# Will this change to a Trainium2 kernel pass its check?

The kernel runs 3 model parts in a row (unet, rnnt, qwen05) on the 8 cores of one Trainium2 chip. It is written with Tile and Bass and kept as a source tree under src/, which a build step joins into one file. The check builds it, runs it in the instruction-level simulator with the race detector on, and compares the outputs with a reference. The source before the change passes.

## The change

~~~diff
--- a/src/qwen05/norm.py
+++ b/src/qwen05/norm.py
@@ -66,6 +66,11 @@
             s.finished(s.dve, done, h.cols)
     for h in p.halves:
         send(k, h)
+    sem = k.x.cc.sems[3 + 0].sem
+    with order.section(k, pool=[k.c.scratch]) as s:
+        for x in range(34, 50, 2):
+            k.nc.gpsimd.wait_ge(sem, x)
+        s.pool.up(k.nc.gpsimd.memset(k.c.scratch[:], 0.0))
 def rows_out(k, p, rows):
     k.x.gather([(cf.OUT, p.out1[t][:], rows[16 * t : 16 * t + 16, :]) for t in range(4)], "R s c -> S (R s) c")
 
~~~

## Review

The diff adds a section at the end of a function in src/qwen05/norm.py that waits on k.x.cc.sems[3] on gpsimd for values 34 to 48 and then clears k.c.scratch. This look reads norm.py around the hunk: which function is it, what does send do, and where does scratch already occur?

~~~text
$ cat -n src/qwen05/norm.py | sed -n '1,76p'
1	from concourse import mybir
2	from src.common import order
3	from src.common import roots
4	from src.common import turn
5	from src.qwen05 import config as cf
6	ALU, ACTF = mybir.AluOpType, mybir.ActivationFunctionType
7	class Norm:
8	    def __init__(self, k, p, h, gain, bank):
9	        self.k, self.p, self.h, self.gain, self.bank = k, p, h, gain, bank
10	    def uses(self):
11	        k, h, psum = self.k, self.h, self.k.arena.over(self.bank)
12	        return dict(pe=[h.h, k.c.ident, *psum], act=[h.bank, h.sq, h.norm, h.h], dve=[h.bank, h.norm, h.h, self.p.cols, *psum], pool=[h.norm, k.c.neg_half])
13	    def step(self, s, step):
14	        v, h, n = self.k.nc.vector, self.h, self.h.norm
15	        if step == 0:
16	            s.act.wait(s.pe, s.pe.n)
17	            s.dve.wait(s.act, s.act.up(self.k.nc.scalar.activation(
18	                out=h.sq[h.span, :], in_=h.both, func=ACTF.Square, scale=cf.C**-0.5, accum_out=n[h.span, 0:1])))
19	            for b in range(2):
20	                s.dve.up(v.tensor_copy(n[h.rows[b], 1:2], n[h.rows[1 - b], 0:1]))
21	            s.dve.own()
22	            s.pool.wait(s.dve, s.dve.up(v.tensor_scalar(
23	                out=n[h.span, 2:3], in0=n[h.span, 0:1], scalar1=n[h.span, 1:2], scalar2=cf.EPS, op0=ALU.add, op1=ALU.add)))
24	            self.rooted = roots.inverse(self.k, s, n[h.span, 3:4], n[h.span, 2:3], h.span.start)
25	        elif step == 1:
26	            s.dve.wait(s.pool, self.rooted)
27	            s.act.wait(s.pool, self.rooted)
28	            scale = [n[rows, 3:4] for rows in h.rows]
29	            self.scaled = [(s.dve, s.dve.up(v.tensor_scalar_mul(h.h[:, 0 : cf.WIDE], h.x[0], scale[0])))]
30	            self.scaled.append((s.act, s.act.up(self.k.nc.scalar.activation(out=h.h[:, cf.WIDE :], in_=h.x[1], func=ACTF.Copy, scale=scale[1]))))
31	        elif step == 2:
32	            for line, count in self.scaled:
33	                s.pe.wait(line, count)
34	            ps = self.k.arena.banks(self.bank)
35	            s.dve.wait(s.pe, s.pe.up(turn.blocks(self.k, ps, [h.h[:, t * 128 : t * 128 + 128] for t in range(cf.KT)], cf.ROWS)))
36	            ps = turn.view(ps, 128, cf.KT * cf.ROWS).rearrange("p (k s) -> p k s", s=cf.ROWS)
37	            gain = self.p.gains[:, self.gain, :].unsqueeze(2).broadcast_to([128, cf.KT, cf.ROWS])
38	            s.finished(s.dve, s.dve.up(v.tensor_tensor(out=h.cols[:], in0=ps, in1=gain, op=ALU.mult)), h.cols)
39	    def send(self):
40	        send(self.k, self.h)
41	def send(k, h, hold=False):
42	    k.x.gather([(h.lane + cf.ROW, h.ht[:].rearrange("p r k s -> p r (k s)"), h.cols[:].rearrange("p k s -> p (k s)"))], "R p f -> S p R f", hold)
43	def first(k, p, rows, work):
44	    nc, v, n, twice = k.nc, k.nc.vector, work.w, slice(0, cf.C - cf.FIRST)
45	    psum = k.arena.over(2)
46	    pe = [rows, work.scaled, k.c.ident, *psum, *k.arena.over(cf.X)]
47	    with order.section(k, dict(pool=[n]), act=[rows, work.sq, n], pe=pe, dve=[rows, work.sq, work.scaled, n, p.cols, *psum], pool=[n, k.c.neg_half]) as s:
48	        s.act.up(nc.scalar.activation(out=work.sq[:, twice.stop :], in_=rows[:, twice.stop :], func=ACTF.Square, scale=cf.C**-0.5, accum_out=n[:, 0:1]))
49	        s.dve.up(v.scalar_tensor_tensor(out=work.sq[:, twice], in0=rows[:, twice], scalar=2.0 / cf.C, in1=rows[:, twice], op0=ALU.mult, op1=ALU.mult, accum_out=n[:, 1:2]))
50	        s.dve.wait(s.act, s.act.n)
51	        s.dve.own()
52	        s.pool.wait(s.dve, s.dve.up(v.tensor_scalar(out=n[:, 2:3], in0=n[:, 0:1], scalar1=n[:, 1:2], scalar2=cf.EPS, op0=ALU.add, op1=ALU.add)))
53	        for h in p.halves:
54	            mine = k.c.ident[0:64, 32 * h.g : 32 * h.g + 32]
55	            for b, at, part in ((0, 0, slice(0, cf.WIDE)), (1, 0, slice(cf.WIDE, cf.FIRST)), (1, cf.FIRST - cf.WIDE, twice)):
56	                out = h.x[b][:, at : at + part.stop - part.start]
57	                s.pe.up(nc.tensor.matmul(out, lhsT=mine, rhs=rows[:, part], start=at == 0, stop=True, skip_group_check=True))
58	        s.dve.wait(s.pool, roots.inverse(k, s, n[:, 3:4], n[:, 2:3]))
59	        s.pe.wait(s.dve, s.dve.up(v.tensor_scalar_mul(work.scaled[:], rows[:], n[:, 3:4])))
60	        s.dve.wait(s.pe, s.pe.up(turn.blocks(k, k.arena.banks(2), [work.scaled[:, t * 128 : t * 128 + 128] for t in range(cf.FIRST // 128)], 64)))
61	        ps = turn.view(k.arena.banks(2), 128, cf.FIRST // 2).rearrange("p (k s) -> p k s", s=64)
62	        for h in p.halves:
63	            for lo, hi in ((0, 5), (5, 7)):
64	                gain = p.gains[:, 0, lo:hi].unsqueeze(2).broadcast_to([128, hi - lo, cf.ROWS])
65	                done = s.dve.up(v.tensor_tensor(out=h.cols[:, lo:hi, :], in0=ps[:, 0 : hi - lo, 32 * h.g : 32 * h.g + 32], in1=gain, op=ALU.mult))
66	            s.finished(s.dve, done, h.cols)
67	    for h in p.halves:
68	        send(k, h)
69	def rows_out(k, p, rows):
70	    k.x.gather([(cf.OUT, p.out1[t][:], rows[16 * t : 16 * t + 16, :]) for t in range(4)], "R s c -> S (R s) c")
~~~

The hunk extends first, whose last lines 67-68 send both halves through send, lines 41-42, to k.x.gather with lane h.lane + cf.ROW. The gather is named there, so this look opens src/common/exchange.py, likely its home: how does gather pick a semaphore, what increments it, and what waits on it?

~~~text
$ cat -n src/common/exchange.py | sed -n '1,80p'
1	from contextlib import contextmanager
2	GROUPS = [list(range(8))]
3	RING, LANES = 3, 11
4	class Exchange:
5	    def __init__(self, k):
6	        self.k, self.rounds = k, []
7	    @contextmanager
8	    def open(self, outs):
9	        with self.k.tc.collective(replica_groups=GROUPS, shared_outs=[t[:] for t in outs], sems=RING + LANES) as self.cc:
10	            yield
11	            for i in range(max(0, len(self.rounds) - RING), len(self.rounds)):
12	                self.read(i)
13	    def read(self, i):
14	        sources = self.rounds[i]
15	        count = self.k.nc.gpsimd.remote_dma_broadcast_local_sem_inc * len(sources)
16	        self.cc.wait_inc(self.cc.sems[i % RING], count, acquire_for_writing=sources, block_collective=True)
17	    def gather(self, moves, pattern, hold=False):
18	        self.round(moves, hold, repeat=pattern)
19	    def scatter(self, moves, pattern):
20	        self.round(moves, rearrange=pattern)
21	    def round(self, moves, hold=False, **pattern):
22	        n, lanes = len(self.rounds), {}
23	        if n >= RING:
24	            self.read(n - RING)
25	        self.rounds.append([src for _, _, src in moves])
26	        for lane, dst, src in moves:
27	            sem, into = self.cc.sems[RING + lane], lanes.setdefault(lane, [0, []])
28	            into[0] += self.cc.remote_dma_broadcast_einops(dst, src, remote_sem=sem, local_sem=self.cc.sems[n % RING], **pattern)
29	            into[1].append(dst)
30	        self.last = lanes
31	        if hold is not None:
32	            self.arrive(hold)
33	    def arrive(self, hold):
34	        for lane, (count, dsts) in self.last.items():
35	            self.cc.wait_inc(self.cc.sems[RING + lane], count, acquire=dsts, block_collective=hold)
~~~

Lines 23-35 show that sems[RING + lane] is the remote semaphore, raised by the broadcast and awaited by wait_inc, and sems[n % RING] the local one; sems[3] is therefore lane 0. Hazards to settle: the count never reached, a count met by another increment, a clear or reset unordered with the wait, gpsimd order blocking sends, and scratch overwritten under a reader. Which moves use lane 0?

~~~text
$ grep -rnE '\blane\b|\bROW\b|cf\.OUT|\bOUT\b|gather\(|scatter\(|arrive\(|scratch|wait_ge|send\(|first\(|hold' src
src/qwen05/down.py:28:    def send(self):
src/qwen05/down.py:31:            self.k.x.scatter([(h.lane + cf.PART + i, h.parts[i][:], h.part[i][:])], "R (S s) c -> S (R s) c")
src/qwen05/norm.py:39:    def send(self):
src/qwen05/norm.py:40:        send(self.k, self.h)
src/qwen05/norm.py:41:def send(k, h, hold=False):
src/qwen05/norm.py:42:    k.x.gather([(h.lane + cf.ROW, h.ht[:].rearrange("p r k s -> p r (k s)"), h.cols[:].rearrange("p k s -> p (k s)"))], "R p f -> S p R f", hold)
src/qwen05/norm.py:43:def first(k, p, rows, work):
src/qwen05/norm.py:68:        send(k, h)
src/qwen05/norm.py:70:    k.x.gather([(cf.OUT, p.out1[t][:], rows[16 * t : 16 * t + 16, :]) for t in range(4)], "R s c -> S (R s) c")
src/qwen05/config.py:15:ROW, MIX, PART, LANES = 0, 1, 2, 4
src/qwen05/config.py:16:OUT = 8
src/qwen05/plan.py:13:        self.g, self.tiles, self.lane = g, (2 * g, 2 * g + 1), cf.LANES * g
src/qwen05/plan.py:21:        self.ht = first(name("ht"), [128, 8, cf.KT, cf.ROWS], BF16)
src/qwen05/fold.py:21:    def send(self):
src/qwen05/fold.py:25:                self.k.x.gather([(h.lane + (cf.ROW, cf.MIX)[i], h.slots[i][:], self.rows[16 * i : 16 * i + 16, :])], "R s c -> S (R s) c")
src/qwen05/up.py:40:    def send(self):
src/qwen05/up.py:42:            self.norm.send()
src/qwen05/heads.py:39:    def send(self):
src/qwen05/heads.py:42:            self.norm.send()
src/qwen05/heads.py:43:        k.x.scatter([(h.lane + cf.MIX, h.mixes[16 * t : 16 * t + 16, :, :], h.mix[t][:]) for t in (1, 0)], "R (S s) d -> S s R d")
src/schedule.py:22:            send(unet_load.second(k, u) + [by_sp] + rnnt_load.w_in(k, r, 1, 2))
src/schedule.py:23:            beside(values + rnnt_load.first(k, r))
src/schedule.py:28:            send(rnnt_load.w_in(k, r, 2, 3))
src/schedule.py:31:            send(rnnt_load.w_back(k, r) + unet_load.fourth(k, u) + rnnt_load.w_in(k, r, 3, 5))
src/schedule.py:34:            send(rnnt_load.w_o(k, r))
src/schedule.py:46:            send(qwen_load.up(k, w[0], 0))
src/schedule.py:48:            unet_layer.send(k, u)
src/schedule.py:50:            send(qwen_load.down(k, w[0], 0) + qwen_load.projections(k, w[1], 1))
src/schedule.py:52:            send(qwen_load.gate(k, w[1], 1))
src/schedule.py:54:            send(qwen_load.mixed(k, w[1], 1, 0) + qwen_load.mixed(k, w[1], 1, 1))
src/schedule.py:56:            send(qwen_load.up(k, w[1], 1))
src/schedule.py:60:            send(qwen_load.down(k, w[1], 1))
src/schedule.py:63:        send(unet_load.first(k, u) + rnnt_load.w_in(k, r, 0, 1))
src/schedule.py:70:        send(rnnt_load.up(k, r) + rnnt_load.down(k, r), gates)
src/schedule.py:73:        send(qwen_load.mixed(k, w[0], 0, 0) + qwen_load.projections(k, w[0], 0) + qwen_load.mixed(k, w[0], 0, 1) + qwen_load.gate(k, w[0], 0), gates)
src/schedule.py:77:        qwen_norm.first(k, q, r.yrows, r)
src/common/stream.py:31:    def send(self, groups, gates=()):
src/common/stream.py:42:                    self.queue.wait_ge(self.gate, gate)
src/common/stream.py:47:                    self.queue.wait_ge(sem, counts[sem])
src/common/stream.py:58:                self.other.wait_ge(self.gate, self.opened + self.early)
(72 lines in all)
~~~

plan.py line 13 gives lane = cf.LANES * g and config.py line 15 ROW = 0, so half 0 sends on lane 0, half 1 on lane 4; up.py, heads.py and fold.py reuse lanes of this form. That list was cut at 40 of 72 lines. Where are scratch and k.x.cc defined or used, and who else touches sems or waits on gpsimd?

~~~text
$ grep -rnE 'scratch|\.cc\b|\.sems\b|gpsimd\.wait_ge|neg_half|Exchange' src
src/qwen05/norm.py:12:        return dict(pe=[h.h, k.c.ident, *psum], act=[h.bank, h.sq, h.norm, h.h], dve=[h.bank, h.norm, h.h, self.p.cols, *psum], pool=[h.norm, k.c.neg_half])
src/qwen05/norm.py:47:    with order.section(k, dict(pool=[n]), act=[rows, work.sq, n], pe=pe, dve=[rows, work.sq, work.scaled, n, p.cols, *psum], pool=[n, k.c.neg_half]) as s:
src/common/roots.py:3:    return s.pool.up(k.nc.gpsimd.tensor_tensor(out=out, in0=x, in1=k.c.neg_half[at : at + x.shape[0], :], op=mybir.AluOpType.pow))
src/common/consts.py:10:        self.neg_half = put("neg_half", [128, 1], F32)
src/common/consts.py:11:        self.centers, self.scratch = put("centers", [80, 80], F32), put("scratch", [1, 8], F32)
src/common/consts.py:17:        g.memset(self.neg_half[:], -0.5)
src/common/exchange.py:4:class Exchange:
src/common/exchange.py:9:        with self.k.tc.collective(replica_groups=GROUPS, shared_outs=[t[:] for t in outs], sems=RING + LANES) as self.cc:
src/common/exchange.py:16:        self.cc.wait_inc(self.cc.sems[i % RING], count, acquire_for_writing=sources, block_collective=True)
src/common/exchange.py:27:            sem, into = self.cc.sems[RING + lane], lanes.setdefault(lane, [0, []])
src/common/exchange.py:28:            into[0] += self.cc.remote_dma_broadcast_einops(dst, src, remote_sem=sem, local_sem=self.cc.sems[n % RING], **pattern)
src/common/exchange.py:35:            self.cc.wait_inc(self.cc.sems[RING + lane], count, acquire=dsts, block_collective=hold)
src/common/kernel.py:14:        self.x = exchange.Exchange(self)
src/common/kernel.py:21:        with order.section(self, pool=[self.c.scratch]) as s:
src/common/kernel.py:22:            self.nc.sync.wait_ge(s.pool.sem, s.pool.up(self.nc.gpsimd.memset(self.c.scratch[:], 0.0)))
src/rnnt/project.py:29:    return dict(pe=[p.w_o, p.trail, pair], act=[pair, p.w, p.hn], dve=[pair, p.stats, p.mv, p.w, p.hn], pool=[p.w, k.c.neg_half])
src/unet/norms.py:24:    return order.section(k, dict(act=[h], pool=[p.w]), pe=[*small, *turned], dve=[*small, *source], pool=[p.w, k.c.neg_half], act=[p.w, *source])
~~~

In the library, wait_inc and collective hold the rule for a semaphore's waits. This look lists where lib/concourse defines them: which engine waits?

~~~text
$ grep -rnE 'def (wait_inc|collective|remote_dma_broadcast_einops|wait_ge|remote_dma_broadcast)|remote_dma_broadcast_local_sem_inc|block_collective' lib/concourse
(library or docs, not printed)
~~~

Scratch sits in consts.py line 11, and kernel.py lines 21-22 clear it. In the library, tile.py lines 607-806 hold the rules of wait_inc; its matched lines say that, without block_collective, the marker of a wait on a slot executes nothing itself. With hold=False from send, where does the wait of lane 0 go?

~~~text
$ cat -n lib/concourse/tile.py | sed -n '727,806p'
(library or docs, not printed)
~~~

The wait of send with hold=False executes nothing on Pool, while readers of the acquired tiles wait for the arrivals. The new waits are raw and name thresholds 34 to 48, so the increments of lane 0 per send decide. bass.py lines 811-855 hold remote_dma_broadcast_einops, found above: by how much does each peer raise the semaphore?

~~~text
$ cat -n lib/concourse/bass.py | sed -n '811,856p'
(library or docs, not printed)
~~~

Lines 811-846 only pass the call on and do not show the increment. Still open are the amount, the base, and the number of lane 0 sends before first. The earlier list of senders was cut, so this look takes calls on Exchange methods in src/, with the callers of first: which rounds use lane 0 before first at schedule.py line 77?

~~~text
$ grep -rnE '\.x\.|\.(gather|scatter|arrive)\(|\.x\b.*Exchange|norm\.first|norm\.send|norms?\.send|priority|Norm\(|LANES' src
src/qwen05/down.py:31:            self.k.x.scatter([(h.lane + cf.PART + i, h.parts[i][:], h.part[i][:])], "R (S s) c -> S (R s) c")
src/qwen05/norm.py:42:    k.x.gather([(h.lane + cf.ROW, h.ht[:].rearrange("p r k s -> p r (k s)"), h.cols[:].rearrange("p k s -> p (k s)"))], "R p f -> S p R f", hold)
src/qwen05/norm.py:70:    k.x.gather([(cf.OUT, p.out1[t][:], rows[16 * t : 16 * t + 16, :]) for t in range(4)], "R s c -> S (R s) c")
src/qwen05/config.py:15:ROW, MIX, PART, LANES = 0, 1, 2, 4
src/qwen05/layer.py:27:            joined(k, Fold(k, p, b), Heads(k, p, a, w, Norm(k, p, b, 2, BANK)))
src/qwen05/layer.py:31:        joined(k, Mixed(k, a, w), Heads(k, p, b, w, Norm(k, p, a, 2 * i + 1, BANK)))
src/qwen05/layer.py:37:        joined(k, Mixed(k, b, w), Up(k, p, a, w, LAST, Norm(k, p, b, 2 * i + 1, BANK)), Down(k, a, w))
src/qwen05/layer.py:41:        joined(k, Fold(k, p, a, last=i == 1), Up(k, p, b, w, LAST, None if i else Norm(k, p, a, 2, BANK)), Table(k, "Exp"), Down(k, b, w))
src/qwen05/plan.py:13:        self.g, self.tiles, self.lane = g, (2 * g, 2 * g + 1), cf.LANES * g
src/qwen05/fold.py:25:                self.k.x.gather([(h.lane + (cf.ROW, cf.MIX)[i], h.slots[i][:], self.rows[16 * i : 16 * i + 16, :])], "R s c -> S (R s) c")
src/qwen05/up.py:42:            self.norm.send()
src/qwen05/heads.py:42:            self.norm.send()
src/qwen05/heads.py:43:        k.x.scatter([(h.lane + cf.MIX, h.mixes[16 * t : 16 * t + 16, :, :], h.mix[t][:]) for t in (1, 0)], "R (S s) d -> S s R d")
src/schedule.py:62:    with tc.manual_schedule(), k.x.open(u.shared + q.shared):
src/schedule.py:77:        qwen_norm.first(k, q, r.yrows, r)
src/common/exchange.py:3:RING, LANES = 3, 11
src/common/exchange.py:9:        with self.k.tc.collective(replica_groups=GROUPS, shared_outs=[t[:] for t in outs], sems=RING + LANES) as self.cc:
src/common/exchange.py:32:            self.arrive(hold)
src/common/kernel.py:14:        self.x = exchange.Exchange(self)
src/unet/leave.py:31:    k.x.gather([(cf.ROWS, p.slots[:], p.yout[:])], "R t c -> S t R c")
src/unet/heads.py:22:    k.x.scatter([(cf.MIX, p.mixes[16 * t : 16 * t + 16, :, :], p.mix[t][:]) for t in range(6)], "R (S s) d -> S s R d")
src/unet/norms.py:18:    k.x.gather([(cf.KT * x + t, out[:], p.h[x][t :: cf.KT, 0 : cf.T]) for t, out in enumerate(p.every[x])], "R p t -> S (R p) t")
src/unet/norms.py:59:    k.x.scatter([(cf.RESID, p.resid_d[:, :], p.res[:])], "R c S t -> S (R c) t")
~~~

The grep printed another user of lane 0: unet/norms.py line 18 gathers on lane KT * x + t, which is 0 for x = t = 0. schedule.py line 62 opens manual_schedule, so trace order likely holds on each engine. This look reads the schedule: which UNet gathers are traced before first at line 77, and what follows it?

~~~text
$ cat -n src/schedule.py | sed -n '33,92p'
33	            k.stream.early = 1
34	            send(rnnt_load.w_o(k, r))
35	            k.stream.early = 0
36	    def ahead():
37	        calls = rnnt_layer.ahead(k, r)
38	        qwen_tables.angles(k, q)
39	        gates.append(k.stream.opened)
40	        return calls, [r.w_back, r.state0, *k.arena.over(4)]
41	    def in_qwen(i, stage):
42	        if stage == "start":
43	            fill.run(k, k.arena.pairs[2], r.w_in, qwen_config.FILL)
44	        elif i == 0 and stage == "project b":
45	            qwen_norm.rows_out(k, q, r.yrows)
46	            send(qwen_load.up(k, w[0], 0))
47	        elif i == 0 and stage == "heads b":
48	            unet_layer.send(k, u)
49	        elif i == 0 and stage == "up a":
50	            send(qwen_load.down(k, w[0], 0) + qwen_load.projections(k, w[1], 1))
51	        elif i == 0 and stage == "up b":
52	            send(qwen_load.gate(k, w[1], 1))
53	        elif i == 1 and stage == "project a":
54	            send(qwen_load.mixed(k, w[1], 1, 0) + qwen_load.mixed(k, w[1], 1, 1))
55	        elif i == 1 and stage == "project b":
56	            send(qwen_load.up(k, w[1], 1))
57	            k.rows(1, enumerate(q.out1))
58	            k.store(0, u.slots, range(3))
59	        elif i == 1 and stage == "up a":
60	            send(qwen_load.down(k, w[1], 1))
61	            k.store(0, u.slots, range(3, 6))
62	    with tc.manual_schedule(), k.x.open(u.shared + q.shared):
63	        send(unet_load.first(k, u) + rnnt_load.w_in(k, r, 0, 1))
64	        beside(unet_load.rows(k, u)[1])
65	        by_sp, alike, values = unet_load.third(k, u)
66	        beside(alike)
67	        k.table("Silu")
68	        gates = []
69	        unet_layer.run(k, u, in_unet, ahead)
70	        send(rnnt_load.up(k, r) + rnnt_load.down(k, r), gates)
71	        k.table("Sigmoid")
72	        gates = rnnt_layer.steps(k, r, u.y, u.yrows, u.yout)
73	        send(qwen_load.mixed(k, w[0], 0, 0) + qwen_load.projections(k, w[0], 0) + qwen_load.mixed(k, w[0], 0, 1) + qwen_load.gate(k, w[0], 0), gates)
74	        k.table("Exp")
75	        qwen_tables.vectors(k, q)
76	        rnnt_layer.mlp(k, r, u.yrows)
77	        qwen_norm.first(k, q, r.yrows, r)
78	        qwen_layer.run(k, q, w, in_qwen)
79	        k.behind_sends()
80	        for h in q.halves:
81	            k.rows(2, zip(h.tiles, h.slots), k.nc.scalar if h.g else None)
~~~

Line 69 runs the UNet layer before first at line 77; UNet gathers traced there come earlier, while leave is likely traced inside qwen at line 48. Whether lane 0 stands at 32 before first depends on the UNet lane constants and on how often the gather at unet/norms.py line 18 runs. What are these constants and who calls the senders in src/unet?

~~~text
$ grep -rnE '^[A-Z, ]*(KT|MIX|ROWS|RESID)[A-Z, ]* = |x\.(gather|scatter)|^def |norms\.[a-z_]+\(|leave\.[a-z_]+\(|\b(every|spread|share|send)\(' src/unet
src/unet/config.py:4:KT = 5
src/unet/config.py:11:RESID, MIX, ROWS = 10, 5, 9
src/unet/layer.py:5:def run(k, p, during, ahead):
src/unet/layer.py:8:    norms.first(k, p)
src/unet/layer.py:14:    norms.second(k, p, pairs[0])
src/unet/layer.py:16:    norms.third(k, p, pairs[3], lambda: during("norm3"))
src/unet/layer.py:20:    leave.residual(k, p)
src/unet/layer.py:22:    leave.run(k, p, *ahead())
src/unet/layer.py:23:def send(k, p):
src/unet/layer.py:24:    leave.send(k, p)
src/unet/project.py:8:def zeros(k, p):
src/unet/project.py:12:def own_positions(k, s, p, every):
src/unet/project.py:17:def uses(k, p):
src/unet/project.py:22:def emit(k, s, p):
src/unet/leave.py:5:def residual(k, p):
src/unet/leave.py:7:def run(k, p, gaps, touched):
src/unet/leave.py:30:def send(k, p):
src/unet/leave.py:31:    k.x.gather([(cf.ROWS, p.slots[:], p.yout[:])], "R t c -> S t R c")
src/unet/conv.py:2:def uses(w, h, pair):
src/unet/conv.py:4:def emit(k, s, w, h, pair, x=None):
src/unet/enter.py:3:def run(k, p):
src/unet/load.py:5:def rows(k, p):
src/unet/load.py:12:def first(k, p):
src/unet/load.py:16:def second(k, p):
src/unet/load.py:18:def third(k, p):
src/unet/load.py:32:def fourth(k, p):
src/unet/heads.py:5:def item(p, q, keys, first, out):
src/unet/heads.py:8:def items(p):
src/unet/heads.py:12:def run(k, p):
src/unet/heads.py:22:    k.x.scatter([(cf.MIX, p.mixes[16 * t : 16 * t + 16, :, :], p.mix[t][:]) for t in range(6)], "R (S s) d -> S s R d")
src/unet/norms.py:12:def halves(t):
src/unet/norms.py:14:def banks(pair):
src/unet/norms.py:16:def send(k, p, n, beside=lambda: None):
src/unet/norms.py:18:    k.x.gather([(cf.KT * x + t, out[:], p.h[x][t :: cf.KT, 0 : cf.T]) for t, out in enumerate(p.every[x])], "R p t -> S (R p) t")
src/unet/norms.py:22:def open_section(k, p, source, h, turned=()):
src/unet/norms.py:25:def convolved(k, p, w, h, pair, n, out, x=None):
src/unet/norms.py:27:def normed(k, s, p, w, h, pair, n, out, gain, bias, func, x=None):
src/unet/norms.py:33:def first(k, p):
src/unet/norms.py:43:    send(k, p, 0)
src/unet/norms.py:46:def second(k, p, pair):
(44 lines in all)
~~~

KT = 5, MIX = 5, RESID = 10 and ROWS = 9, so the other UNet lanes are not 0. norms.send is called with n = 0 at line 43; the layer runs first, second and third, so x for n = 2 is likely 0 again, giving two earlier rounds. How does the race detector treat a wait that increments from several peers can meet?

~~~text
$ grep -rnE '[Ss]emaphore race|SemaphoreRace|race on (a )?semaphore|(partial|intermediate|ambiguous).{0,40}(wait|increment|semaphore)|(increments?|incrementers?).{0,60}(unordered|any order|either order|not ordered|could (have )?(met|satisf))|wait.{0,50}(could|can|may) be (met|satisfied)' lib/concourse
(library or docs, not printed)
~~~

The grep pointed to race_detector.pyi line 42 and race_detector.py line 11, which name SemaphoreRace as a Rust class without showing its rule. The increments per peer also remain open, as do the lines of n = 2. This look asks docs: what do the pages say of races on semaphores, of waits with several incrementing senders, and of a broadcast's increments?

~~~text
$ grep -rnE '([Ss]emaphore|wait_ge|increment).{0,120}\b(race|races|racy)\b|\b(race|races|racy)\b.{0,120}([Ss]emaphore|wait_ge|increment)|remote_sem.{0,100}(by|\+) ?(2|16|inc)|different (queues|engines|cores).{0,60}increment' docs
(library or docs, not printed)
~~~

The docs lines did not show how a semaphore race is judged. The increment per peer and the lines for n = 2 stay open. Which result does the check give for the eight graded waits?

## Verdict

1. The change adds a Pool section after both sends in first: raw waits on sems[3] at 34, 36 and so on to 48, then a clear of scratch.
2. Before, exchange.py line 35 announced one count for the whole round, and with hold=False Pool executed no wait for it (tile.py lines 745-751). Now Pool stops at eight thresholds within that round.
3. Count: exchange.py line 27 gives slot RING + lane; plan.py line 13 and ROW = 0 put half 0 on lane 0, half 1 on lane 4. UNet norms.py line 18 uses lane 0 earlier, likely twice (n = 0 and n = 2). If each of 8 peers adds 2, the base is 32 and the round ends at 48. The amount per peer was not read: open, but the thresholds fit it.
4. Deadlock: both sends are traced before the waits under manual_schedule (schedule.py line 62), so each core likely issues its sends before it stops. Not proved, weighed as small.
5. Scratch: the grep shows its other access in src/ as the Pool clear at kernel.py lines 21-22, also a clear to 0.0, so values do not change.
6. The heaviest risk is the thresholds 34 to 46. Separate cores raise lane 0 and no line read orders those cores among themselves, so any peer can meet 34. Only 48 needs the whole round. The detector has a SemaphoreRace class (race_detector.pyi line 42); its rule was not read. It likely fires here.

Forecast: semaphore race.

## The check

~~~text
tile_stack_unet_rnnt_qwen05.py: 47 modules, 1672 lines
E   concourse.bass_interp.WorkerRaceCondition: Worker process crashed during simulation: 1 (exit code 1), 2 (exit code 1), 3 (exit code 1), 4 (exit code 1), 5 (exit code 1), 6 (exit code 1), 7 (exit code 1), 8 (exit code 1)
E   Worker 1 raised bass_rust.SemaphoreRace: core 5 (I-2150) increments semaphore 113:collective_3_88 from 34 to 36 and is ordered neither after Pool (I-2161)'s wait for it >= 34 nor after core 0 (I-2150) (incremented it to 34), which that wait counted: on hardware it may land first and be what that wait saw instead.
E   (The other workers' errors are in this exception's `raised`, and on stderr.)
1 failed
~~~

## Finding the cause

The run ended in SemaphoreRace: worker 1 reports that core 5's increment from 34 to 36 is ordered neither after Pool's wait for 34 nor after core 0's increment to 34. Each increment there adds 2. check.log can show the other workers: which waits and increments do they name, and do any concern 48 or a later round?

~~~text
$ grep -rnE 'SemaphoreRace: core' check.log
31:bass_rust.SemaphoreRace: core 7 (I-2150) increments semaphore 113:collective_3_88 from 34 to 36 and is ordered neither after Pool (I-2161)'s wait for it >= 34 nor after core 5 (I-2150) (incremented it to 34), which that wait counted: on hardware it may land first and be what that wait saw instead.
47:bass_rust.SemaphoreRace: core 5 (I-2150) increments semaphore 113:collective_3_88 from 34 to 36 and is ordered neither after Pool (I-2161)'s wait for it >= 34 nor after core 0 (I-2150) (incremented it to 34), which that wait counted: on hardware it may land first and be what that wait saw instead.
63:bass_rust.SemaphoreRace: core 5 (I-2150) increments semaphore 113:collective_3_88 from 34 to 36 and is ordered neither after Pool (I-2161)'s wait for it >= 34 nor after core 7 (I-2150) (incremented it to 34), which that wait counted: on hardware it may land first and be what that wait saw instead.
79:bass_rust.SemaphoreRace: core 5 (I-2150) increments semaphore 113:collective_3_88 from 34 to 36 and is ordered neither after Pool (I-2161)'s wait for it >= 34 nor after core 2 (I-2150) (incremented it to 34), which that wait counted: on hardware it may land first and be what that wait saw instead.
95:bass_rust.SemaphoreRace: core 5 (I-2150) increments semaphore 113:collective_3_88 from 34 to 36 and is ordered neither after Pool (I-2161)'s wait for it >= 34 nor after core 3 (I-2150) (incremented it to 34), which that wait counted: on hardware it may land first and be what that wait saw instead.
111:bass_rust.SemaphoreRace: core 5 (I-2150) increments semaphore 113:collective_3_88 from 34 to 36 and is ordered neither after Pool (I-2161)'s wait for it >= 34 nor after core 4 (I-2150) (incremented it to 34), which that wait counted: on hardware it may land first and be what that wait saw instead.
127:bass_rust.SemaphoreRace: core 5 (I-2150) increments semaphore 113:collective_3_88 from 34 to 36 and is ordered neither after Pool (I-2161)'s wait for it >= 34 nor after core 1 (I-2150) (incremented it to 34), which that wait counted: on hardware it may land first and be what that wait saw instead.
143:bass_rust.SemaphoreRace: core 5 (I-2150) increments semaphore 113:collective_3_88 from 34 to 36 and is ordered neither after Pool (I-2161)'s wait for it >= 34 nor after core 6 (I-2150) (incremented it to 34), which that wait counted: on hardware it may land first and be what that wait saw instead.
158:E   Worker 1 raised bass_rust.SemaphoreRace: core 5 (I-2150) increments semaphore 113:collective_3_88 from 34 to 36 and is ordered neither after Pool (I-2161)'s wait for it >= 34 nor after core 0 (I-2150) (incremented it to 34), which that wait counted: on hardware it may land first and be what that wait saw instea
~~~

All eight printed races lie at the step from 34 to 36 and none names 48. The first counted increment ends at 34 and each printed one adds 2, so lane 0 stood at 32. A wait for 48 is sound if no peer's next lane 0 send can come early. Which step in layer.py traces the next send of half 0 after first?

~~~text
$ cat -n src/qwen05/layer.py | sed -n '1,45p'
1	from src.common import fill
2	from src.common.order import Table, joined
3	from src.qwen05 import config as cf
4	from src.qwen05.down import Down
5	from src.qwen05.fold import Fold
6	from src.qwen05.heads import Heads
7	from src.qwen05.mixed import Mixed
8	from src.qwen05.norm import Norm
9	from src.qwen05.project import Project
10	from src.qwen05.up import Up
11	FIRST, LAST = slice(0, 3), slice(3, 5)
12	BANK = 2
13	def run(k, p, weights, during):
14	    a, b = p.halves
15	    during(0, "start")
16	    def warm(w, count):
17	        if count:
18	            fill.run(k, k.arena.pairs[0], w.v, count)
19	    for i, w in enumerate(weights):
20	        if i == 0:
21	            joined(k, Project(k, p, a, w), Heads(k, p, a, w, behind=True))
22	            during(i, "project a")
23	        else:
24	            warm(w, cf.WARM[0])
25	            joined(k, Project(k, p, a, w))
26	            during(i, "project a")
27	            joined(k, Fold(k, p, b), Heads(k, p, a, w, Norm(k, p, b, 2, BANK)))
28	            warm(w, cf.WARM[1])
29	        joined(k, Project(k, p, b, w))
30	        during(i, "project b")
31	        joined(k, Mixed(k, a, w), Heads(k, p, b, w, Norm(k, p, a, 2 * i + 1, BANK)))
32	        during(i, "heads b")
33	        k.table("Silu")
34	        warm(w, cf.WARM[2])
35	        joined(k, Up(k, p, a, w, FIRST))
36	        during(i, "up a")
37	        joined(k, Mixed(k, b, w), Up(k, p, a, w, LAST, Norm(k, p, b, 2 * i + 1, BANK)), Down(k, a, w))
38	        warm(w, cf.WARM[3])
39	        joined(k, Up(k, p, b, w, FIRST))
40	        during(i, "up b")
41	        joined(k, Fold(k, p, a, last=i == 1), Up(k, p, b, w, LAST, None if i else Norm(k, p, a, 2, BANK)), Table(k, "Exp"), Down(k, b, w))
42	    for t in range(2):
43	        joined(k, Fold(k, p, b, last=True, tiles=(t,)))
~~~

By the earlier grep, heads.py lines 42-43 send a norm and then scatter the mixes. This look reads the file: does the next lane 0 round depend on mixes that this core scatters from Pool after the new wait?

~~~text
$ cat -n src/qwen05/heads.py | sed -n '1,50p'
1	from src.common import attend
2	from src.common import order
3	from src.qwen05 import config as cf
4	class Heads(order.Stage):
5	    def __init__(self, k, p, h, w, norm=None, behind=False):
6	        self.k, self.p, self.h, self.w, self.norm, self.behind = k, p, h, w, norm, behind
7	    def items(self):
8	        p, h, out = self.p, self.h, []
9	        for n in range(4):
10	            j, t = n % 2, h.tiles[1 - n // 2]
11	            rows, own = slice(j * cf.HEAD, (j + 1) * cf.HEAD), 128 * (t % 2 + 1)
12	            keys = [(0, cf.HALF * f.g, f.k[rows, :]) for f in p.halves[: h.g]] + [(0, cf.HALF * h.g, h.k[rows, 0:own])]
13	            values = [p.halves[r // 2].v[:, r % 2, rows] for r in range(t + 1)]
14	            q = h.q[rows, t % 2 * 128 : t % 2 * 128 + 128]
15	            out.append(attend.Item(q=q, keys=keys, shape=(1, 128 * (t + 1)), masked=True, values=values, bias=p.bv[:, self.w.layer, rows], out=h.mix[t % 2][:, rows]))
16	        return out
17	    def uses(self):
18	        k, p, h = self.k, self.p, self.h
19	        psum, known = k.arena.over(0, 2, 4, 6), [x for f in p.halves[: h.g + 1] for x in (f.k, f.v)]
20	        parts = dict(pe=[h.q, self.w.v, *known, p.mask, k.c.ident, *p.p, *p.pt, *psum], act=[*psum, h.soft, *p.p, *p.pt], dve=[*psum, h.soft, *p.pt, p.bv])
21	        for line, tensors in (self.norm.uses() if self.norm else {}).items():
22	            parts[line] = parts.get(line, []) + tensors
23	        return parts
24	    def emit(self, s):
25	        k, p, h, norm = self.k, self.p, self.h, self.norm
26	        for line, n in h.ready if self.behind else ():
27	            s.pe.wait(line, n)
28	        steps = {(0, False): 1, (1, True): 2} if norm else {}
29	        if norm:
30	            norm.step(s, 0)
31	        def beside(s, step, late):
32	            if (step, late) in steps:
33	                norm.step(s, steps[step, late])
34	        scores = [k.arena.pairs[x][:, b : b + 1, :] for x in (0, 3) for b in range(2)]
35	        fill = (self.w.v[:].rearrange("p t c -> p (t c)"), *cf.STEP_FILL)
36	        done = attend.run(k, s, self.items(), p.p, p.pt, h.soft, p.mask[:], scores, (4, 5), (2, 0), 0, 3, lambda n: n > 1, fill, beside)
37	        for t in range(2):
38	            s.finished(s.dve, done[3 - 2 * t], h.mix[t])
39	    def send(self):
40	        k, h = self.k, self.h
41	        if self.norm:
42	            self.norm.send()
43	        k.x.scatter([(h.lane + cf.MIX, h.mixes[16 * t : 16 * t + 16, :, :], h.mix[t][:]) for t in (1, 0)], "R (S s) d -> S s R d")
~~~

In layer.py the next half 0 norm is at line 31, beside Mixed on half 0, while Heads at line 21 scatters that half's mixes by heads.py line 43. With the scatter behind the wait in trace order, a peer's next lane 0 send likely follows it. Does the check pass with one wait, for the full 48?

The check names SemaphoreRace on collective_3_88: in worker 1, core 5 raises it from 34 to 36 unordered with Pool's wait for 34 and with core 0's increment to 34. The slot is sems[RING + 0], lane 0 of half 0's gather at norm.py line 42, raised by exchange.py line 28. It stood at 32, because the first counted increment ended at 34; eight cores adding 2 each make 48. Nothing orders the cores' increments among themselves, so the added line range(34, 50, 2) with its wait_ge starts with a threshold that any core may meet; the same holds for each threshold below 48. The full count asks for all eight increments, so their order does not matter, and it implies all lower thresholds.

~~~diff
--- a/src/qwen05/norm.py
+++ b/src/qwen05/norm.py
@@ -68,8 +68,7 @@
         send(k, h)
     sem = k.x.cc.sems[3 + 0].sem
     with order.section(k, pool=[k.c.scratch]) as s:
-        for x in range(34, 50, 2):
-            k.nc.gpsimd.wait_ge(sem, x)
+        k.nc.gpsimd.wait_ge(sem, 48)
         s.pool.up(k.nc.gpsimd.memset(k.c.scratch[:], 0.0))
 def rows_out(k, p, rows):
     k.x.gather([(cf.OUT, p.out1[t][:], rows[16 * t : 16 * t + 16, :]) for t in range(4)], "R s c -> S (R s) c")
~~~

The check likely passes: Pool waits once for all eight increments of the round, 32 + 8 * 2 = 48, and then clears scratch. The next lane 0 increments likely come after this wait, since half 0's next norm needs the mixes that each core scatters behind it. Outputs should match the reference.

~~~text
tile_stack_unet_rnnt_qwen05.py: 47 modules, 1671 lines
Relative error of output 0 in the simulator: 2.669e-03
Relative error of output 1 in the simulator: 3.640e-03
Relative error of output 2 in the simulator: 4.242e-03
1 passed
~~~

## Why

In src/qwen05/norm.py the change made Pool wait on sems[3], lane 0 of half 0's gather, at 34, 36 and so on to 48. Worker 1 raised SemaphoreRace: core 5's increment from 34 to 36 was ordered neither after Pool's wait for 34 nor after core 0's increment to 34, which that wait had counted, so either could have met it. The eight printed races all name the wait for 34; the runs do not show whether 36 to 46 would fail alone. With one wait for 48 in place of the eight, and the clear of scratch kept, the check passed.

In these runs a Pool wait for the first part of a round that several cores raise failed, while counting the round whole, as exchange.py lines 28 and 35 do, held.

Read before the verdict: src/qwen05/norm.py:1-76, src/common/exchange.py:1-80, lib/concourse/tile.py:727-806, lib/concourse/bass.py:811-856, src/schedule.py:33-92.
